# Will this change to a Trainium2 kernel pass its check?

The kernel runs 3 model parts in a row (bertb, ebf, cerebras) on the 8 cores of one Trainium2 chip. It is written with Tile and Bass and kept as a source tree under src/, which a build step joins into one file. The check builds it, runs it in the instruction-level simulator with the race detector on, and compares the outputs with a reference. The source before the change passes.

## The change

~~~diff
--- a/src/bertb/config.py
+++ b/src/bertb/config.py
@@ -4,7 +4,7 @@
 A_TOKENS, B_TOKENS = 512, 768
 A, B = 64, 96
 GROUP = {"A": 4, "B": 6}
-PARTS = (("A", 384, 2), ("B", 0, 3))
+PARTS = (("B", 0, 3), ("A", 384, 2))
 SHARD = ("core_a", "core_b")
 def shard_spec():
     by_head = (None, SHARD)
--- a/src/bertb/ffn.py
+++ b/src/bertb/ffn.py
@@ -5,23 +5,22 @@
 from src.common.types import AF, P
 from src.common.views import tile_of
 M = FF // P
-def up(ctx):
+OWN = {"A": A, "B": B}
+def up(ctx, part):
     nc, mem = ctx.nc, ctx.mem
-    cols, ring = ctx.share["b.cols"], Ring(mem, range(8))
+    cols, ring = ctx.share["b.cols"], Ring(mem, (2, 3, 6, 7))
     for m in range(M):
-        ps = ring.next(P, A + B)
-        accumulate(nc, ps[:], ((tile_of(mem["b.wup"][:, k, :], m, M), mem["b.x1T"][:, k, :]) for k in range(KT)))
-        last = nc.scalar.activation(mem["b.hid"][:, m, :], ps[:], AF.Gelu_apprx_tanh, bias=cols.col("up", m), scale=1.0)
-    return last
+        ps = ring.next(P, OWN[part])
+        accumulate(nc, ps[:], ((tile_of(mem["b.wup"][:, k, :], m, M), mem[f"b.x1T{part}"][:, k, :]) for k in range(KT)))
+        nc.scalar.activation(mem[f"b.hid{part}"][:, m, :], ps[:], AF.Gelu_apprx_tanh, bias=cols.col("up", m), scale=1.0)
 def down(ctx, part):
-    nc, mem = ctx.nc, ctx.mem
-    first, n = (0, B) if part == "B" else (B, A)
+    nc, mem, n = ctx.nc, ctx.mem, OWN[part]
     r, small = mem[f"b.r{part}"], mem[f"b.small{part}"]
-    ps = mem.bank(0 if part == "B" else 2, (n, D))
+    ps = mem.bank(0, (n, D))
     for a, size in chunks(D, 512):
-        terms = [(mem["b.hid"][:, k, first : first + n], mem["b.wdown"][:, k, a : a + size]) for k in range(M)]
+        terms = [(mem[f"b.hid{part}"][:, k, :], mem["b.wdown"][:, k, a : a + size]) for k in range(M)]
         accumulate(nc, ps[:, a : a + size], [*terms, (ctx.consts.ones[0:1, :n], mem["b.rows"][:, 1, a : a + size])])
     evac.add(nc, r[:], ps[:], r[:])
-    norms.stats(ctx, r[:], small)
+    norms.stats(ctx, r[:], small, "pool")
     norms.apply(ctx, r[:], small, (mem[f"b.y{part}"][:],), mem["b.gm"], mem["b.bm"], r[:])
 
--- a/src/bertb/plan.py
+++ b/src/bertb/plan.py
@@ -9,7 +9,7 @@
         *(Buf(f"b.w{n}", (KT, HEADS * 64), "b.in", "b.att") for n in "qkv"),
         Buf("b.bv", (HEADS * 64,), "b.in", "b.att"),
         Buf("b.raw", (32,), "b.in", "b.qkv"),
-        Buf("b.cols", (32,), "b.in", "b.up", F32),
+        Buf("b.cols", (32,), "b.in", "b.down", F32),
         Buf("b.rows", (2, D), "b.in", "b.down", parts=1),
         Buf("b.kT", (HEADS, T), "b.qkv", "b.att"),
         Buf("b.qT", (HEADS, T // 2), "b.qkv", "b.att"),
@@ -18,23 +18,24 @@
         Buf("b.part", (2, 3, 3), "b.att", "b.att", F32),
         Buf("b.top", (2, 3), "b.att", "b.att"),
         *(Buf(f"b.{n}", (384,), "b.att", "b.att", F32, parts=64) for n in ("log", "inv")),
-        Buf("b.wo", (8, D), "b.in", "b.mix"),
-        Buf("b.wup", (KT, FF), "b.in", "b.up"),
+        Buf("b.wo", (8, D), "b.in", "b.up"),
+        Buf("b.wup", (KT, FF), "b.in", "b.down"),
         Buf("b.wdown", (FF // 128, D), "b.in", "b.down"),
-        Buf("b.hid", (FF // 128, A + B), "b.up", "b.down"),
-        Buf("b.x1T", (KT, A + B), "b.mix", "b.up"),
-        *(Buf(f"b.{n}", (D,), "b.in", "b.mix", parts=B) for n in ("ga", "ba")),
+        *(Buf(f"b.{n}", (D,), "b.in", "b.up", parts=B) for n in ("ga", "ba")),
         *(Buf(f"b.{n}", (D,), "b.in", "b.down", parts=B) for n in ("gm", "bm")),
     ]
     for part, tokens, own in (("A", A_TOKENS, A), ("B", B_TOKENS, B)):
+        late = "b.down" if part == "A" else "b.up"
         out += [
-            Buf(f"b.mix{part}", (8, 2, own // 2), "b.att", "b.mix"),
-            Buf(f"b.got{part}", (2, 8, own // 2), "b.att", "b.mix"),
-            Buf(f"b.own{part}", (D,), "b.in", "b.mix", parts=own),
-            Buf(f"b.r{part}", (D,), "b.mix", "b.down", F32, parts=own),
+            Buf(f"b.mix{part}", (8, 2, own // 2), "b.att", "b.up"),
+            Buf(f"b.got{part}", (2, 8, own // 2), "b.att", "b.up"),
+            Buf(f"b.own{part}", (D,), "b.in", "b.up", parts=own),
+            Buf(f"b.r{part}", (D,), "b.mix", late, F32, parts=own),
             Buf(f"b.h{part}", (D,), "b.mix", "b.up", parts=own),
-            Buf(f"b.y{part}", (D,), "b.down", "e.merge", parts=own),
-            Buf(f"b.small{part}", (16,), "b.mix", "b.down", F32, parts=own),
+            Buf(f"b.x1T{part}", (KT, own), "b.mix", late),
+            Buf(f"b.hid{part}", (FF // 128, own), late, late),
+            Buf(f"b.y{part}", (D,), late, "e.merge", parts=own),
+            Buf(f"b.small{part}", (16,), "b.mix", late, F32, parts=own),
         ]
     return out
 
--- a/src/bertb/proj.py
+++ b/src/bertb/proj.py
@@ -10,7 +10,7 @@
     nc, mem = ctx.nc, ctx.mem
     n = B if part == "B" else A
     got, own, r, h, small = (mem[f"b.{k}{part}"] for k in ("got", "own", "r", "h", "small"))
-    ps = mem.bank(0 if part == "A" else 2, (n, D))
+    ps = mem.bank(0, (n, D))
     for a, size in chunks(D, 512):
         terms = [(ctx.consts.ones[0:1, :n], mem["b.rows"][:, 0, a : a + size])]
         for slot, parts in ((0, P), (1, 64)):
@@ -18,9 +18,8 @@
             terms += [(mine[g], mem["b.wo"][:parts, slot * 4 + g, a : a + size]) for g in range(4)]
         last = accumulate(nc, ps[:, a : a + size], terms)
     evac.add(nc, r[:], ps[:], own[:])
-    norms.stats(ctx, r[:], small)
+    norms.stats(ctx, r[:], small, "act" if part == "B" else "pool")
     norms.apply(ctx, r[:], small, (h[:], r[:]), mem["b.ga"], mem["b.ba"], r[:])
-    first = 0 if part == "B" else B
-    to_features(ctx, Ring(mem, (4 if part == "A" else 5,)), h[:], mem["b.x1T"][:, :, first : first + n], "act")
+    to_features(ctx, Ring(mem, (4 if part == "A" else 5,)), h[:], mem[f"b.x1T{part}"][:], "act")
     return last
 
--- a/src/bertb/qkv.py
+++ b/src/bertb/qkv.py
@@ -34,7 +34,7 @@
                 out = mem["b.kT"][base : base + 64, 2 * slot + base // 64, start : start + n]
                 evac.add_bias(ctx.nc, "act", out, ps[base : base + 64], cols.col(f"k{slot}", 0, 64, base))
     own = HALF * (ctx.pid % 2)
-    for start, n in ((384, 256), (0, 384)):
+    for start, n in ((0, 384), (384, 256)):
         for slot, parts in ((0, P), (1, 64)):
             ps = _project(ctx, acc, "q", slot, parts, xT[:, :, bass.ds(own + start, n)])
             for base in range(0, parts, 64):
--- a/src/common/consts.py
+++ b/src/common/consts.py
@@ -2,7 +2,7 @@
 from src.common.types import ALU, EPS, F32, P
 def buffers(first, last):
     return [Buf("k.ident", (P,), first, last), Buf("k.ones", (P,), first, last),
-            Buf("k.eps", (1,), first, last, F32), Buf("k.zeros", (4,), first, last)]
+            Buf("k.power", (1,), first, last, F32), Buf("k.eps", (1,), first, last, F32), Buf("k.zeros", (4,), first, last)]
 class Consts:
     def __init__(self, ctx):
         nc, mem = ctx.nc, ctx.mem
@@ -10,7 +10,8 @@
         nc.gpsimd.memset(self.ident[:], 0.0)
         nc.gpsimd.affine_select(out=self.ident[:], in_=self.ident[:], compare_op=ALU.not_equal, fill=1.0, base=0, pattern=[[-1, P]], channel_multiplier=1)
         nc.vector.memset(self.ones[:], 1.0)
-        self.eps, self.zeros = mem["k.eps"], mem["k.zeros"]
+        self.eps, self.zeros, self.power = mem["k.eps"], mem["k.zeros"], mem["k.power"]
+        nc.vector.memset(self.power[:], -0.5)
         nc.vector.memset(self.eps[:], EPS)
         nc.vector.memset(self.zeros[:], 0.0)
 
--- a/src/common/norms.py
+++ b/src/common/norms.py
@@ -1,7 +1,7 @@
 from src.common.order import follow
 from src.common.types import AF, ALU
 CHUNK = 384
-def stats(ctx, x, small):
+def stats(ctx, x, small, root="act"):
     nc, n = ctx.nc, x.shape[0]
     width = x.shape[1]
     pieces = -(-width // CHUNK)
@@ -9,9 +9,13 @@
     for c in range(pieces):
         nc.vector.bn_stats(out=raw[:, c, :], in_=x[:, c * CHUNK : min(width, (c + 1) * CHUNK)])
     nc.vector.bn_aggr(out=small[:n, 0:2], in_=raw)
-    inverse_root(ctx, small[:n, 1:2])
-def inverse_root(ctx, var):
+    inverse_root(ctx, small[:n, 1:2], root)
+def inverse_root(ctx, var, root="act"):
     nc, n = ctx.nc, var.shape[0]
+    if root == "pool":
+        nc.gpsimd.tensor_tensor(out=var, in0=var, in1=ctx.consts.eps[:n, :], op=ALU.add)
+        nc.gpsimd.tensor_tensor(out=var, in0=var, in1=ctx.consts.power[:n, :], op=ALU.pow)
+        return
     nc.scalar.activation(var, var, AF.Ln, bias=ctx.consts.eps[:n, :], scale=1.0)
     nc.scalar.activation(var, var, AF.Exp, scale=-0.5)
 def tables(ctx, after=None):
--- a/src/ebf/consts.py
+++ b/src/ebf/consts.py
@@ -6,6 +6,9 @@
     nc.gpsimd.affine_select(out=flip[:], in_=flip[:], compare_op=ALU.not_equal, fill=1.0, base=1 - TILE, pattern=[[1, TILE]], channel_multiplier=1)
     nc.gpsimd.memset(mask[:], 0.0)
     nc.gpsimd.memset(mask[:, HALO : HALO + T], 1.0)
+def edges_of_gathered(ctx):
+    ctx.nc.gpsimd.memset(ctx.mem["e.xh"][:, 0], 0.0)
+    ctx.nc.gpsimd.memset(ctx.mem["e.xh"][:, 9], 0.0)
 def diagonals(ctx):
     nc, cols, diag = ctx.nc, ctx.share["t.cols"], ctx.mem["e.diag"]
     for i in range(cols.n):
--- a/src/ebf/norm.py
+++ b/src/ebf/norm.py
@@ -10,9 +10,7 @@
 def gather(ctx, y):
     nc, mem = ctx.nc, ctx.mem
     small, xn, xnT, xh = mem["e.small"], mem["e.xn"], mem["e.xnT"], mem["e.xh"]
-    nc.gpsimd.memset(xh[:, 0], 0.0)
-    nc.gpsimd.memset(xh[:, 9], 0.0)
-    norms.stats(ctx, y[:], small)
+    norms.stats(ctx, y[:], small, "pool")
     norms.center(ctx, y[:], small, xn[:])
     to_features(ctx, Ring(mem, (4,)), xn[:], xnT[:].rearrange("p k (u m) -> p k u m", m=GROUP), "dve", true_order)
     exchange.all_gather(ctx, xh[:, 1:9], xnT[:], "R p k t -> S p R k t")
--- a/src/ebf/plan.py
+++ b/src/ebf/plan.py
@@ -8,8 +8,8 @@
         Buf("e.raw", (112,), "b.in", "b.mix"),
         Buf("e.cols", (112,), "b.in", "e.down", F32),
         Buf("t.raw", (120,), "b.in", "b.mix"),
-        Buf("t.cols", (120,), "b.in", "b.up", F32),
-        Buf("e.diag", ((TAPS + MERGE_TAPS) * m, 128), "b.up", "e.merge"),
+        Buf("t.cols", (120,), "b.in", "e.in", F32),
+        Buf("e.diag", ((TAPS + MERGE_TAPS) * m, 128), "e.x", "e.merge"),
         Buf("e.flip", (TILE,), "b.in", "e.att"),
         Buf("e.mask", (WIN + 8 * OWN,), "b.in", "e.merge"),
         Buf("e.bias", (HEADS, TILES, T), "b.mix", "e.att", parts=TILE),
@@ -19,13 +19,13 @@
         Buf("e.win1", (KT, GATE), "b.att", "e.in"),
         Buf("e.win0", (KT, GATE), "b.mix", "e.in"),
         Buf("e.wo", (8, D), "e.x", "e.mix"),
-        Buf("e.wout", (m, D), "b.down", "e.conv"),
+        Buf("e.wout", (m, D), "e.x", "e.conv"),
         Buf("e.wmerge", (m, D), "e.x", "e.merge"),
         Buf("e.wmup", (KT, MUP), "e.qkv", "e.up"),
         Buf("e.wmdown", (MUP // 128, D), "e.qkv", "e.down"),
         Buf("e.xn", (D,), "b.down", "e.x", parts=OWN),
         Buf("e.xnT", (KT, OWN), "b.down", "e.in"),
-        Buf("e.xh", (10, KT, OWN), "b.down", "e.in"),
+        Buf("e.xh", (10, KT, OWN), "b.mix", "e.in"),
         Buf("e.edge", (KT, 8), "e.x", "e.x"),
         Buf("e.ha", (KT, T), "e.x", "e.att"),
         Buf("e.hq", (KT, 8 * Q), "e.x", "e.qkv"),
--- a/src/schedule.py
+++ b/src/schedule.py
@@ -33,20 +33,23 @@
     stage(ctx)
     b_att.run(ctx)
     stage(ctx)
-    for part in "AB":
+    for part in "BA":
         b_proj.send(ctx, part)
     for name in ("e.cols", "t.cols", "c.cols"):
         ctx.share[name].convert(ctx)
     e_consts.early(ctx)
-    b_proj.run(ctx, "A")
+    e_consts.edges_of_gathered(ctx)
+    stage(ctx)
     landed = b_proj.run(ctx, "B")
     e_loads.w_in(ctx, 0, landed)
     e_loads.attention(ctx, landed)
-    norms.tables(ctx, b_ffn.up(ctx))
-    e_consts.diagonals(ctx)
+    b_ffn.up(ctx, "B")
+    b_proj.run(ctx, "A")
+    b_ffn.down(ctx, "B")
+    stage(ctx)
+    e_norm.gather(ctx, ctx.mem["b.yB"])
     e_loads.output(ctx, None)
-    b_ffn.down(ctx, "B")
-    e_norm.gather(ctx, ctx.mem["b.yB"])
+    b_ffn.up(ctx, "A")
     b_ffn.down(ctx, "A")
     stage(ctx)
 def ebf(ctx):
@@ -55,6 +58,7 @@
     e_qkv.prepare(ctx)
     e_loads.merge(ctx, landed)
     e_norm.all_tokens(ctx)
+    e_consts.diagonals(ctx)
     e_local.expand(ctx, 1)
     e_local.center(ctx)
     last = e_local.expand(ctx, 0)
~~~

## Review

The diff moves stages, splits b.hid and b.x1T per part, reorders parts and adds a pow root on gpsimd. Which stage calls and stage names does src/schedule.py hold before the change, and how many stage calls are there?

~~~text
$ cat -n src/schedule.py | sed -n '1,80p'
1	from contextlib import ExitStack
2	from src.bertb import attention as b_att, ffn as b_ffn, loads as b_loads, output as b_out, plan as b_plan, proj as b_proj, qkv as b_qkv
3	from src.cerebras import attention as c_att, ffn as c_ffn, loads as c_loads, norm as c_norm, pick as c_pick, plan as c_plan, proj as c_proj, qkv as c_qkv
4	from src.common import consts, norms
5	from src.common.arena import Arena
6	from src.common.context import Ctx
7	from src.common.order import stage
8	from src.common.stream import Stream
9	from src.ebf import attention as e_att, consts as e_consts, ffn as e_ffn, loads as e_loads, local as e_local, merge as e_merge, norm as e_norm, plan as e_plan, qkv as e_qkv
10	STAGES = (*b_plan.STAGES, *e_plan.STAGES, *c_plan.STAGES)
11	def buffers():
12	    return [*consts.buffers(STAGES[0], STAGES[-1]), *b_plan.buffers(), *e_plan.buffers(), *c_plan.buffers()]
13	def run(tc, ins, outs):
14	    with ExitStack() as stack:
15	        mem = Arena(tc, stack, buffers(), STAGES)
16	        ctx = Ctx(tc, {k: v[:] for k, v in ins.items()}, [o[:] for o in outs], mem, tc.nc.partition_id())
17	        ctx.stream = Stream(ctx)
18	        ctx.consts = consts.Consts(ctx)
19	        bert(ctx)
20	        ebf(ctx)
21	        cerebras(ctx)
22	def bert(ctx):
23	    b_loads.first(ctx)
24	    b_qkv.prepare(ctx)
25	    b_loads.second(ctx)
26	    e_loads.vectors(ctx)
27	    c_loads.vectors(ctx)
28	    b_loads.third(ctx)
29	    ctx.share["b.cols"].convert(ctx, "act")
30	    norms.tables(ctx)
31	    b_qkv.run(ctx)
32	    e_loads.w_in(ctx, 1)
33	    stage(ctx)
34	    b_att.run(ctx)
35	    stage(ctx)
36	    for part in "AB":
37	        b_proj.send(ctx, part)
38	    for name in ("e.cols", "t.cols", "c.cols"):
39	        ctx.share[name].convert(ctx)
40	    e_consts.early(ctx)
41	    b_proj.run(ctx, "A")
42	    landed = b_proj.run(ctx, "B")
43	    e_loads.w_in(ctx, 0, landed)
44	    e_loads.attention(ctx, landed)
45	    norms.tables(ctx, b_ffn.up(ctx))
46	    e_consts.diagonals(ctx)
47	    e_loads.output(ctx, None)
48	    b_ffn.down(ctx, "B")
49	    e_norm.gather(ctx, ctx.mem["b.yB"])
50	    b_ffn.down(ctx, "A")
51	    stage(ctx)
52	def ebf(ctx):
53	    e_norm.own_window(ctx)
54	    landed = e_norm.edges(ctx)
55	    e_qkv.prepare(ctx)
56	    e_loads.merge(ctx, landed)
57	    e_norm.all_tokens(ctx)
58	    e_local.expand(ctx, 1)
59	    e_local.center(ctx)
60	    last = e_local.expand(ctx, 0)
61	    for part in "BA":
62	        b_out.send(ctx, part, landed)
63	    e_loads.ffn(ctx, last)
64	    norms.tables(ctx, last)
65	    e_local.normalize(ctx)
66	    e_qkv.run(ctx)
67	    for part in "BA":
68	        b_out.store(ctx, part)
69	    stage(ctx)
70	    e_att.run(ctx)
71	    stage(ctx)
72	    e_att.send(ctx)
73	    e_local.convolve(ctx)
74	    e_local.project(ctx)
75	    landed = e_merge.attention_output(ctx)
76	    c_loads.first(ctx, landed)
77	    c_loads.second(ctx, landed)
78	    c_att.mask(ctx)
79	    c_pick.make(ctx)
80	    e_merge.run(ctx, ctx.mem["b.yB"])
~~~

The diff changes buffer lifetimes by stage name. The stage call sits at src/schedule.py lines 33, 35, 51, 69 and 71 among the lines read, and line 5 there imports Arena from src/common/arena.py. How does the arena place buffers and banks, and what does it refuse?

~~~text
$ cat -n src/common/arena.py | sed -n '1,73p'
1	from dataclasses import dataclass
2	from random import Random
3	from src.common.types import BF16, F32, P, size_of
4	SBUF_BYTES = 212_800
5	BANK_BYTES = 2048
6	TRIES = 400
7	BANKS = 8
8	@dataclass(frozen=True)
9	class Buf:
10	    name: str
11	    free: tuple
12	    first: str
13	    last: str
14	    dtype: object = BF16
15	    parts: int = P
16	    @property
17	    def nbytes(self):
18	        n = size_of(self.dtype)
19	        for f in self.free:
20	            n *= f
21	        return -(-n // 32) * 32
22	def assign(bufs, stages):
23	    at = {s: i for i, s in enumerate(stages)}
24	    spans = {b.name: (at[b.first], at[b.last]) for b in bufs}
25	    assert len(spans) == len(bufs) and all(a <= b for a, b in spans.values())
26	    order, dice, worst = sorted(bufs, key=lambda b: (-b.nbytes, b.name)), Random(1), None
27	    for _ in range(TRIES):
28	        offsets, worst = _place(order, spans)
29	        if worst is None:
30	            return offsets
31	        order.remove(worst)
32	        order.insert(dice.randrange(max(1, len(order) // 2)), worst)
33	    raise AssertionError(f"arena: {worst.name} ({worst.nbytes} B) does not fit in {worst.first}..{worst.last}")
34	def _place(order, spans):
35	    placed, offsets = [], {}
36	    for b in order:
37	        first, last = spans[b.name]
38	        spot = 0
39	        for low, high, a, z in sorted(placed):
40	            if a <= last and first <= z:
41	                if spot + b.nbytes <= low:
42	                    break
43	                spot = max(spot, high)
44	        if spot + b.nbytes > SBUF_BYTES:
45	            return None, b
46	        placed.append((spot, spot + b.nbytes, first, last))
47	        offsets[b.name] = spot
48	    return offsets, None
49	class Arena:
50	    def __init__(self, tc, stack, bufs, stages):
51	        self.offsets = assign(bufs, stages)
52	        self.bufs = {b.name: b for b in bufs}
53	        self.sbuf = stack.enter_context(tc.sbuf_pool(name="arena", bufs=1))
54	        self.psum = stack.enter_context(tc.psum_pool(name="banks", bufs=1))
55	        self.tiles, self.count = {}, 0
56	    def __getitem__(self, name):
57	        if name not in self.tiles:
58	            b = self.bufs[name]
59	            self.tiles[name] = self.sbuf.tile([b.parts, *b.free], b.dtype, name=name.replace(".", "_"), offset=self.offsets[name])
60	        return self.tiles[name]
61	    def fresh(self, name):
62	        self.tiles.pop(name, None)
63	        return self[name]
64	    def bank(self, first, shape, dtype=F32):
65	        self.count += 1
66	        return self.psum.tile(list(shape), dtype, name=f"bank{first}_{self.count}", offset=first * BANK_BYTES)
67	class Ring:
68	    def __init__(self, arena, slots):
69	        self.arena, self.slots, self.turn = arena, list(slots), 0
70	    def next(self, *shape, dtype=F32):
71	        slot = self.slots[self.turn % len(self.slots)]
72	        self.turn += 1
73	        return self.arena.fresh(slot) if isinstance(slot, str) else self.arena.bank(slot, shape, dtype)
~~~

The arena shares bytes by stage spans (arena.py lines 36-48). The lifetimes in src/bertb/plan.py are given by stage names. Which names does STAGES hold there, and in what order?

~~~text
$ cat -n src/bertb/plan.py | sed -n '1,39p'
1	from src.bertb.config import A, A_TOKENS, B, B_TOKENS, D, FF, GROUP, HEADS, KT, T
2	from src.common.arena import Buf
3	from src.common.types import F32
4	STAGES = ("b.in", "b.qkv", "b.att", "b.mix", "b.up", "b.down")
5	def buffers():
6	    out = [
7	        *(Buf(f"b.x{part}{half}", (m // 2, D), "b.in", "b.qkv") for half in range(2) for part, m in GROUP.items()),
8	        Buf("b.xT", (KT, T), "b.in", "b.att"),
9	        *(Buf(f"b.w{n}", (KT, HEADS * 64), "b.in", "b.att") for n in "qkv"),
10	        Buf("b.bv", (HEADS * 64,), "b.in", "b.att"),
11	        Buf("b.raw", (32,), "b.in", "b.qkv"),
12	        Buf("b.cols", (32,), "b.in", "b.up", F32),
13	        Buf("b.rows", (2, D), "b.in", "b.down", parts=1),
14	        Buf("b.kT", (HEADS, T), "b.qkv", "b.att"),
15	        Buf("b.qT", (HEADS, T // 2), "b.qkv", "b.att"),
16	        Buf("b.v", (T // 128, HEADS, 128), "b.qkv", "b.att"),
17	        *(Buf(f"b.pT{i}", (T // 128, 384), "b.att", "b.att") for i in range(2)),
18	        Buf("b.part", (2, 3, 3), "b.att", "b.att", F32),
19	        Buf("b.top", (2, 3), "b.att", "b.att"),
20	        *(Buf(f"b.{n}", (384,), "b.att", "b.att", F32, parts=64) for n in ("log", "inv")),
21	        Buf("b.wo", (8, D), "b.in", "b.mix"),
22	        Buf("b.wup", (KT, FF), "b.in", "b.up"),
23	        Buf("b.wdown", (FF // 128, D), "b.in", "b.down"),
24	        Buf("b.hid", (FF // 128, A + B), "b.up", "b.down"),
25	        Buf("b.x1T", (KT, A + B), "b.mix", "b.up"),
26	        *(Buf(f"b.{n}", (D,), "b.in", "b.mix", parts=B) for n in ("ga", "ba")),
27	        *(Buf(f"b.{n}", (D,), "b.in", "b.down", parts=B) for n in ("gm", "bm")),
28	    ]
29	    for part, tokens, own in (("A", A_TOKENS, A), ("B", B_TOKENS, B)):
30	        out += [
31	            Buf(f"b.mix{part}", (8, 2, own // 2), "b.att", "b.mix"),
32	            Buf(f"b.got{part}", (2, 8, own // 2), "b.att", "b.mix"),
33	            Buf(f"b.own{part}", (D,), "b.in", "b.mix", parts=own),
34	            Buf(f"b.r{part}", (D,), "b.mix", "b.down", F32, parts=own),
35	            Buf(f"b.h{part}", (D,), "b.mix", "b.up", parts=own),
36	            Buf(f"b.y{part}", (D,), "b.down", "e.merge", parts=own),
37	            Buf(f"b.small{part}", (16,), "b.mix", "b.down", F32, parts=own),
38	        ]
39	    return out
~~~

The diff changes four lines of src/ebf/plan.py. Which buffers and stages does that file hold, and with what first and last stage?

~~~text
$ cat -n src/ebf/plan.py | sed -n '1,58p'
1	from src.common.arena import Buf
2	from src.common.types import F32
3	from src.ebf.config import D, GATE, HEADS, KT, MERGE_TAPS, MUP, OWN, PAIR, Q, T, TAPS, TILE, TILES, WIN
4	STAGES = ("e.x", "e.in", "e.qkv", "e.att", "e.conv", "e.mix", "e.merge", "e.up", "e.down")
5	def buffers():
6	    m = GATE // 128
7	    out = [
8	        Buf("e.raw", (112,), "b.in", "b.mix"),
9	        Buf("e.cols", (112,), "b.in", "e.down", F32),
10	        Buf("t.raw", (120,), "b.in", "b.mix"),
11	        Buf("t.cols", (120,), "b.in", "b.up", F32),
12	        Buf("e.diag", ((TAPS + MERGE_TAPS) * m, 128), "b.up", "e.merge"),
13	        Buf("e.flip", (TILE,), "b.in", "e.att"),
14	        Buf("e.mask", (WIN + 8 * OWN,), "b.in", "e.merge"),
15	        Buf("e.bias", (HEADS, TILES, T), "b.mix", "e.att", parts=TILE),
16	        *(Buf(f"e.w{n}", (KT, HEADS * 64), "b.mix", "e.att") for n in "qkv"),
17	        Buf("e.rows", (2, D), "b.in", "e.down", parts=1),
18	        Buf("e.bv", (HEADS * 64,), "b.in", "e.att"),
19	        Buf("e.win1", (KT, GATE), "b.att", "e.in"),
20	        Buf("e.win0", (KT, GATE), "b.mix", "e.in"),
21	        Buf("e.wo", (8, D), "e.x", "e.mix"),
22	        Buf("e.wout", (m, D), "b.down", "e.conv"),
23	        Buf("e.wmerge", (m, D), "e.x", "e.merge"),
24	        Buf("e.wmup", (KT, MUP), "e.qkv", "e.up"),
25	        Buf("e.wmdown", (MUP // 128, D), "e.qkv", "e.down"),
26	        Buf("e.xn", (D,), "b.down", "e.x", parts=OWN),
27	        Buf("e.xnT", (KT, OWN), "b.down", "e.in"),
28	        Buf("e.xh", (10, KT, OWN), "b.down", "e.in"),
29	        Buf("e.edge", (KT, 8), "e.x", "e.x"),
30	        Buf("e.ha", (KT, T), "e.x", "e.att"),
31	        Buf("e.hq", (KT, 8 * Q), "e.x", "e.qkv"),
32	        Buf("e.hg", (KT, WIN), "e.x", "e.in"),
33	        Buf("e.both", (2 * m, WIN), "e.in", "e.conv"),
34	        Buf("e.kT", (2, T), "e.qkv", "e.att"),
35	        Buf("e.qT", (HEADS, 8 * Q), "e.qkv", "e.att"),
36	        Buf("e.v", (T // 128, HEADS, 128), "e.qkv", "e.att"),
37	        *(Buf(f"e.p{i}", (T,), "e.att", "e.att", parts=TILE) for i in range(4)),
38	        *(Buf(f"e.pT{i}", (T // 128, 8 * Q), "e.att", "e.att") for i in range(2)),
39	        Buf("e.peak", (4,), "e.att", "e.att", F32),
40	        *(Buf(f"e.{n}", (8 * Q,), "e.att", "e.att", F32, parts=64) for n in ("log", "inv")),
41	        Buf("e.mix", (8, 2, Q), "e.att", "e.merge"),
42	        Buf("e.got", (8, 2, Q), "e.att", "e.mix"),
43	        Buf("e.cen", (m, WIN), "e.in", "e.conv"),
44	        Buf("e.sq", (m, WIN), "e.in", "e.qkv"),
45	        Buf("e.rstd", (WIN,), "e.qkv", "e.qkv"),
46	        Buf("e.var", (WIN,), "e.qkv", "e.qkv", F32),
47	        Buf("e.z", (m, PAIR), "e.conv", "e.conv"),
48	        Buf("e.pair", (2 * KT, PAIR), "e.conv", "e.merge"),
49	        Buf("e.sum", (2 * KT, OWN), "e.merge", "e.merge"),
50	        Buf("e.hid", (MUP // 128, OWN), "e.up", "e.down"),
51	        Buf("e.hT", (KT, OWN), "e.merge", "e.up"),
52	        Buf("e.h", (D,), "e.merge", "e.up", parts=OWN),
53	        Buf("e.r", (D,), "e.merge", "e.down", F32, parts=OWN),
54	        Buf("e.t", (D,), "e.merge", "e.merge", F32, parts=OWN),
55	        Buf("e.y", (2, D), "e.down", "c.up", parts=OWN),
56	        Buf("e.small", (16,), "b.down", "e.down", F32, parts=OWN),
57	    ]
58	    return out + [Buf(f"e.{n}", (D,), "e.x", "e.merge", parts=OWN) for n in ("gm", "bm")]
~~~

The diff moves reads of b.wo and b.wup, and the call e_loads.output, in time. Which queue and which follow does src/ebf/loads.py use for w_in, attention and output?

~~~text
$ cat -n src/ebf/loads.py | sed -n '1,57p'
1	import concourse.bass as bass
2	from src.common.params import Columns, repeated
3	from src.common.types import BF16, P
4	from src.common.views import by_rows, column, heads_then_rest, spread
5	from src.ebf.config import GATE, HEADS, KT, Q, T, TILES
6	PADDED = 1540
7	def vectors(ctx):
8	    ins, stream, mem = ctx.ins, ctx.stream, ctx.mem
9	    b = lambda n: ins[f"ebf_{n}"]
10	    views = {n: spread(b(n)) for n in ("g_a", "b_a", "g_g", "b_g", "b_o", "g_s", "b_s", "b_out", "b_mup")}
11	    views |= {"b_in": spread(b("b_in")[:GATE]), "b_in_value": spread(b("b_in")[GATE:])}
12	    for n in "qk":
13	        views |= {f"{n}0": column(b(f"b_{n}")[:P]), f"{n}1": column(b(f"b_{n}")[P:])}
14	    taps = {"taps": b("taps").rearrange("j (p m) -> p j m", p=P)}
15	    taps |= {f"merge{h}": b("merge_taps")[:, h * 768 : (h + 1) * 768].rearrange("j (p m) -> p j m", p=P) for h in range(2)}
16	    for name, columns in (("e", Columns(ctx, "e", views)), ("t", Columns(ctx, "t", taps))):
17	        ctx.share[f"{name}.cols"] = columns
18	        columns.load(ctx)
19	    stream.load(mem["e.rows"], [(mem["e.rows"][:, i, :], b(n).unsqueeze(0)) for i, n in enumerate(("b_merge", "b_mdown"))])
20	    stream.load(mem["e.bv"], [repeated(mem["e.bv"], b("b_v"))])
21	    nc, q = ctx.nc, ctx.nc.gpsimd
22	    box = ctx.share["pos_bias"] = nc.dram_tensor("pos_bias_padded", [HEADS, PADDED], BF16)
23	    zeros = ctx.consts.zeros[:HEADS, :]
24	    q.dma_start(out=box[:, 0:1], in_=zeros[:, 0:1])
25	    q.dma_start(out=box[:, 1536:PADDED], in_=zeros)
26	    q.dma_start(out=box[:, 1:1536], in_=b("pos_bias"))
27	def w_in(ctx, half, after=None):
28	    tile, view = ctx.mem[f"e.win{half}"], by_rows(ctx.ins["ebf_w_in"])
29	    ctx.stream.load(tile, [(tile[:], view[:, :, half * GATE : (half + 1) * GATE])], after)
30	def attention(ctx, after):
31	    mem, box, parity, pieces = ctx.mem, ctx.share["pos_bias"], ctx.pid % 2, []
32	    for n in "kqv":
33	        weight(ctx, f"e.w{n}", f"ebf_w_{n}", after)
34	    for head in range(HEADS):
35	        for s in range(2):
36	            rows = box[head : head + 1, bass.ds(Q + 2 * Q * s - 2 * s - Q * parity, 1394)]
37	            view = bass.AP(tensor=rows.tensor, offset=rows.offset, ap=[[1, Q], [192, TILES], [1, T]])
38	            pieces.append((mem["e.bias"][s * Q : (s + 1) * Q, head, :, :], view))
39	    ctx.stream.load(mem["e.bias"], pieces, after)
40	def output(ctx, after):
41	    weight(ctx, "e.wout", "ebf_w_out", after)
42	def merge(ctx, after):
43	    upper, lower = heads_then_rest(ctx.ins["ebf_w_o"])
44	    wo = ctx.mem["e.wo"]
45	    ctx.stream.load(wo, [(wo[:, 0:4, :], upper), (wo[:64, 4:8, :], lower)], after)
46	    view = ctx.ins["ebf_w_merge"].rearrange("(h p k) n -> p h k n", h=2, k=KT)
47	    tile = ctx.mem["e.wmerge"]
48	    ctx.stream.load(tile, [(tile[:, h * KT : (h + 1) * KT, :], view[:, h]) for h in range(2)], after)
49	    for n in ("gm", "bm"):
50	        ctx.stream.load(ctx.mem[f"e.{n}"], [repeated(ctx.mem[f"e.{n}"], ctx.ins[f"ebf_{n[0]}_{n[1:]}"])], after)
51	def ffn(ctx, after):
52	    weight(ctx, "e.wmup", "ebf_w_mup", after)
53	    weight(ctx, "e.wmdown", "ebf_w_mdown", after)
54	def weight(ctx, name, key, after=None, pieces=1):
55	    tile, view = ctx.mem[name], by_rows(ctx.ins[key])
56	    n = view.shape[1] // pieces
57	    ctx.stream.load(tile, [(tile[:, i * n : (i + 1) * n, :], view[:, i * n : (i + 1) * n, :]) for i in range(pieces)], after)
~~~

A main hazard is e.wout: planned from e.x in the diff but loaded in the b.down stage before up A. Which sizes does src/bertb/config.py give?

~~~text
$ cat -n src/bertb/config.py | sed -n '1,13p'
1	T, D, FF = 1280, 768, 3072
2	HEADS, HD = 3, 64
3	KT = D // 128
4	A_TOKENS, B_TOKENS = 512, 768
5	A, B = 64, 96
6	GROUP = {"A": 4, "B": 6}
7	PARTS = (("A", 384, 2), ("B", 0, 3))
8	SHARD = ("core_a", "core_b")
9	def shard_spec():
10	    by_head = (None, SHARD)
11	    spec = {f"bertb_w_{n}": by_head for n in "qkv"}
12	    spec |= {f"bertb_b_{n}": (SHARD,) for n in "qkv"}
13	    return spec
~~~

Hazards named: e.wout bytes shared with b.down tenants, ALU.pow on the Pool engine. Which sizes does src/ebf/config.py give for the placement?

~~~text
$ cat -n src/ebf/config.py | sed -n '1,20p'
1	T, D, FF, GATE, MUP = 768, 768, 3072, 1536, 1536
2	HEADS, HD = 3, 64
3	KT = D // 128
4	OWN = 96
5	GROUP = 6
6	HALO = 4
7	WIN = OWN + 2 * HALO
8	PAIR = OWN + 2
9	Q = 49
10	TILE = 2 * Q
11	TILES = 4
12	XH = 828
13	TAPS, MERGE_TAPS = 7, 3
14	SHARD = ("core_a", "core_b")
15	def shard_spec():
16	    by_head = (None, SHARD)
17	    spec = {f"ebf_w_{n}": by_head for n in "qkv"}
18	    spec |= {f"ebf_b_{n}": (SHARD,) for n in "qkv"}
19	    spec["ebf_pos_bias"] = (SHARD, None)
20	    return spec
~~~

The placement in arena.py lines 33-48 counts the cerebras buffers too. Which buffers and spans does src/cerebras/plan.py hold?

~~~text
$ cat -n src/cerebras/plan.py | sed -n '1,41p'
1	from src.cerebras.config import COLS, D, HM, KH, KT, OWN, PACK, SLOTS, T, TILES
2	from src.common.arena import Buf
3	from src.common.types import F32
4	STAGES = ("c.x", "c.qkv", "c.att", "c.proj", "c.norm", "c.up", "c.down", "c.out")
5	def buffers():
6	    return [
7	        *(Buf(f"c.w{n}", (KT, 256), "e.conv", "c.qkv") for n in "qkv"),
8	        Buf("c.wup", (KT, HM * 128), "e.conv", "c.up"),
9	        Buf("c.wo", (KT, COLS), "e.mix", "c.proj"),
10	        Buf("c.wdown", (HM, D), "e.mix", "c.down"),
11	        Buf("c.raw", (64,), "b.in", "b.mix"),
12	        Buf("c.cols", (64,), "b.in", "c.up", F32),
13	        Buf("c.bv", (256,), "e.mix", "c.qkv"),
14	        Buf("c.rows", (2, COLS), "b.in", "c.out", parts=1),
15	        Buf("c.mask", (384,), "e.mix", "c.att"),
16	        Buf("c.xn", (768,), "e.down", "c.x", parts=OWN),
17	        Buf("c.xnT", (KH, OWN), "e.down", "c.qkv"),
18	        Buf("c.xh", (8, KH, OWN), "e.down", "c.x"),
19	        Buf("c.hT", (KT, SLOTS * OWN), "c.x", "c.qkv"),
20	        Buf("c.kT", (2, T), "c.qkv", "c.att"),
21	        Buf("c.qT", (2, T), "c.qkv", "c.att"),
22	        Buf("c.v", (TILES, 2, 128), "c.qkv", "c.att"),
23	        *(Buf(f"c.p{i}", (T,), "c.att", "c.att") for i in range(3)),
24	        *(Buf(f"c.pT{i}", (TILES, 128), "c.att", "c.att") for i in range(3)),
25	        *(Buf(f"c.peak{i}", (3,), "c.att", "c.att", F32) for i in range(3)),
26	        Buf("c.mix", (3, 128), "c.att", "c.norm"),
27	        Buf("c.got", (8, 3, 128), "c.att", "c.proj"),
28	        Buf("c.x3", (8, COLS), "e.down", "c.proj", parts=OWN),
29	        Buf("c.pick", (2 * 128 + OWN,), "e.merge", "c.proj", parts=OWN),
30	        Buf("c.res", (TILES, COLS), "c.proj", "c.out", F32),
31	        Buf("c.pack", (TILES, PACK), "c.proj", "c.up", F32),
32	        Buf("c.all", (8, TILES, PACK), "c.proj", "c.norm", F32),
33	        Buf("c.small", (TILES, 2), "c.norm", "c.norm", F32),
34	        Buf("c.x2", (TILES, D), "c.norm", "c.norm"),
35	        Buf("c.h2T", (KT, T), "c.norm", "c.up"),
36	        Buf("c.hid", (HM, T), "c.up", "c.down"),
37	        Buf("c.part", (TILES, D), "c.down", "c.out"),
38	        *(Buf(f"c.sums{t}", (8, COLS), "c.down", "c.out") for t in range(TILES)),
39	        *(Buf(f"c.y{t}", (COLS,), "c.out", "c.out") for t in range(TILES)),
40	        *(Buf(f"c.ys{t}", (D,), "c.down", "c.out") for t in range(TILES)),
41	    ]
~~~

The new root in norms.py runs tensor_tensor with ALU.pow on the gpsimd engine. Which lines of lib/concourse accept or refuse pow there?

~~~text
$ grep -rnE '\bpow\b' lib/concourse
(library or docs, not printed)
~~~

pow is listed for the Pool engine alone in lib/concourse/numerics/gpsimd.py lines 55 and 99, so that hazard closes. The sizes place e.wout near b.down tenants, but the cerebras sizes are open. Which COLS, HM, KT, D and T does src/cerebras/config.py set?

~~~text
$ cat -n src/cerebras/config.py | sed -n '1,22p'
1	T, D, FF, HALF = 256, 1536, 6144, 768
2	HD = 128
3	KH = HALF // 128
4	KT = D // 128
5	TILES = T // 128
6	COLS = D // 8
7	HID = FF // 8
8	HM = HID // 128
9	SLOTS, OWN, GROUP = 3, 96, 6
10	SCALE = 0.088388348
11	MASKED = -1e30
12	PACK = COLS // 2 + 6
13	PAIR, CORE = ("core_a", "core_b"), ("core_a", "core_b", "hbm")
14	def unit_of(head, tile):
15	    g, j = divmod(head, 3)
16	    return {(0, 0): (2 * g, 0), (1, 0): (2 * g, 1), (2, 0): (2 * g + 1, 1), (0, 1): (2 * g, 2), (1, 1): (2 * g + 1, 0), (2, 1): (2 * g + 1, 2)}[j, tile]
17	def shard_spec():
18	    spec = {f"cerebras_w_{n}": (None, PAIR) for n in "qkv"}
19	    spec |= {f"cerebras_b_{n}": (PAIR,) for n in "qkv"}
20	    spec |= {f"cerebras_w_{n}": (None, CORE) for n in ("o", "up")}
21	    spec |= {f"cerebras_b_{n}": (CORE,) for n in ("o", "up", "down")}
22	    return spec | {"cerebras_w_down": (CORE, None)}
~~~

src/cerebras/config.py lines 1-12 give T 256, D 1536, COLS 192, HM 6, KT 12. The arena makes tiles at a given offset inside one pool (arena.py line 59). Which lines of docs/ describe release, offsets, overlap or deadlock of Tile's slots?

~~~text
$ grep -rnE 'offset=.*(tile|pool)|(tile|slot|pool).*(overlap|deadlock|released|release)' docs
(library or docs, not printed)
~~~

The docs search pointed to 02-tile.md lines 48 to 61 on overlapping tile offsets. What does the page say of an older or newer tile on shared bytes that is used later in program order?

~~~text
$ cat -n docs/trainium-docs/programming-models/02-tile.md | sed -n '46,92p'
(library or docs, not printed)
~~~

02-tile.md says that a new tile's first write waits for the last use of tiles written earlier on its bytes. e.wout first-fits at 30720, on b.wdown and b.wup. The question now is whether the check accepts the early e.wout load and the other moves.

## Verdict

1. The change splits up per part as down already was, puts B first, moves diagonals to ebf, and uses a Pool root.
2. Weightiest risk: e.wout is planned from e.x but loaded in b.down before up A (src/ebf/loads.py 40-41). By first fit (arena.py 33-48), e.diag ends at 30720 and c.wup (from stage e.conv) likely starts at 49152, so e.wout (12*768*2 = 18432 bytes) likely lies at 30720-49152, on b.wdown (0-36864) and b.wup (36864-73728). Both were written earlier. 02-tile.md says the first write waits for their last use, in up A and down A. Neither reads e.wout. b.hidA, written later, spans b.down with both weights and cannot lie there.
3. PSUM banks now reused (0, 1, 2, 3, 6, 7) are fresh tiles in program order (arena.py 64-66).
4. ALU.pow exists on Pool (numerics/gpsimd.py 55).

Forecast: passes.

## The check

~~~text
tile_stack_bertb_ebf_cerebras.py: 45 modules, 1699 lines
Relative error of output 0 in the simulator: 2.595e-03
Relative error of output 1 in the simulator: 4.678e-03
Relative error of output 2 in the simulator: 5.329e-03
1 passed
~~~

## What the pass rests on

The changed kernel passes, with output errors from 2.595e-03 to 5.329e-03. The buffer choice in question is the span of e.xh, whose memsets moved ahead of a new stage barrier. How do the stubs of Tile in lib/concourse/tile_rust.pyi describe no_sync_barrier?

~~~text
$ grep -rnE no_sync_barrier lib/concourse
(library or docs, not printed)
~~~

The memsets of e.xh stand in edges_of_gathered, before the new stage call. Which plan line now holds e.xh, and which lines name b.ga, b.ba and own, candidates for its bytes if the span began at b.down?

~~~text
$ grep -rnE '"e\.xh"|"ga", "ba"|b\.own|edges_of_gathered|stage\(ctx\)|b_proj\.run' src
src/ebf/norm.py:12:    small, xn, xnT, xh = mem["e.small"], mem["e.xn"], mem["e.xnT"], mem["e.xh"]
src/ebf/norm.py:23:    xh, edge = mem["e.xh"], mem["e.edge"]
src/ebf/norm.py:33:    xh, parity = mem["e.xh"], ctx.pid % 2
src/ebf/consts.py:9:def edges_of_gathered(ctx):
src/ebf/consts.py:10:    ctx.nc.gpsimd.memset(ctx.mem["e.xh"][:, 0], 0.0)
src/ebf/consts.py:11:    ctx.nc.gpsimd.memset(ctx.mem["e.xh"][:, 9], 0.0)
src/ebf/plan.py:28:        Buf("e.xh", (10, KT, OWN), "b.mix", "e.in"),
src/schedule.py:33:    stage(ctx)
src/schedule.py:35:    stage(ctx)
src/schedule.py:41:    e_consts.edges_of_gathered(ctx)
src/schedule.py:42:    stage(ctx)
src/schedule.py:43:    landed = b_proj.run(ctx, "B")
src/schedule.py:47:    b_proj.run(ctx, "A")
src/schedule.py:49:    stage(ctx)
src/schedule.py:54:    stage(ctx)
src/schedule.py:73:    stage(ctx)
src/schedule.py:75:    stage(ctx)
src/schedule.py:89:    stage(ctx)
src/common/order.py:7:def stage(ctx):
src/bertb/plan.py:24:        *(Buf(f"b.{n}", (D,), "b.in", "b.up", parts=B) for n in ("ga", "ba")),
src/bertb/plan.py:32:            Buf(f"b.own{part}", (D,), "b.in", "b.up", parts=own),
src/bertb/loads.py:34:    for n in ("ga", "ba", "gm", "bm"):
src/bertb/loads.py:44:        m, tile = GROUP[part], ctx.mem[f"b.own{part}"]
~~~

The grep showed e.xh at src/ebf/plan.py line 28, a stage call right after the memsets (schedule.py lines 41-42), and b.ga, b.ba and own kept to b.up. The earlier grep of lib/concourse pointed to tile_rust.pyi lines 823-824 for no_sync_barrier. What does the comment above it say the barrier orders?

~~~text
$ cat -n lib/concourse/tile_rust.pyi | sed -n '805,826p'
(library or docs, not printed)
~~~

The comment in tile_rust.pyi says that, within one basic block, what was traced before the barrier stays ahead of what follows it on each engine, with no waits added. If a strict barrier comes later, loops, branches and block() sections that follow that strict barrier are no longer covered, and no_sync_barrier has to be called anew after it. In a tile_critical body the call has no effect. The memsets stand before that barrier and run A after it. The open question is whether a later planned start of e.xh lets the memsets wait for users behind the barrier.

The span of e.xh from b.mix keeps its bytes apart from the tiles used until b.up. Started at b.down, e.xh likely shares bytes with b.ga, b.ba or b.ownA, loaded earlier and last used in b_proj.run of A (schedule.py line 47). The memsets of edges_of_gathered (line 41) must then wait for that last use, while the stage call of line 42 keeps them ahead of it. Tile's scheduler should find the cycle and refuse the kernel with a deadlock at the build.

~~~diff
--- a/src/ebf/plan.py
+++ b/src/ebf/plan.py
@@ -25,7 +25,7 @@
         Buf("e.wmdown", (MUP // 128, D), "e.qkv", "e.down"),
         Buf("e.xn", (D,), "b.down", "e.x", parts=OWN),
         Buf("e.xnT", (KT, OWN), "b.down", "e.in"),
-        Buf("e.xh", (10, KT, OWN), "b.mix", "e.in"),
+        Buf("e.xh", (10, KT, OWN), "b.down", "e.in"),
         Buf("e.edge", (KT, 8), "e.x", "e.x"),
         Buf("e.ha", (KT, T), "e.x", "e.att"),
         Buf("e.hq", (KT, 8 * Q), "e.x", "e.qkv"),
~~~

Deadlock at the build, in the text of Tile's scheduler: the memsets of e.xh wait for the release of tiles on its bytes that are last used behind the stage barrier.

~~~text
tile_stack_bertb_ebf_cerebras.py: 45 modules, 1699 lines
E   concourse.bass_interp.DeadlockException: Deadlock detected!
E   Tile e_xh_1105 (needed by I-1106, InstMemset from src/ebf/consts.py:10) is waiting for a slot of tag 'offset=159744 bytes=11520 bufs=1 align_bytes=32' of pool 'arena' (bufs=1); live tiles on the bytes of that tag's free slots: b_ba_222, b_ga_217, b_gotB_1082.
E   If tiles on the same bytes must be live at the same time, give one of them other bytes, for example with offset= or a larger ring window.
Core 0 deadlocked waiting for tile slot e_xh_1105 (space=SB, bytes=1474560, tag=Some("offset=159744 bytes=11520 bufs=1 align_bytes=32_arena_95")) in I-1106
Core 0 deadlocked waiting for tile slot e_xh_1105 (space=SB, bytes=1474560, tag=Some("offset=159744 bytes=11520 bufs=1 align_bytes=32_arena_95")) in I-1107
(cores stuck: [0]; every core's waits and its program are in check.log)
1 failed
~~~

## Why

The change moves the two memsets of e.xh ahead of a new stage call in src/schedule.py and starts the span of e.xh in src/ebf/plan.py at b.mix; this kernel passed. With only that start set to b.down, Tile's scheduler stopped the build: e.xh waited for bytes at offset 159744, where b.ba, b.ga and b.gotB were live. Their last reads stand behind the stage call, b.gotB in b_proj.run of B, b.ga and b.ba in that of A. The runs isolate this span, but not the early load of e.wout, the Pool root or the order of PARTS. In these runs the kernel passed when the span of e.xh began at b.mix, and deadlocked at the build when it began at b.down and tiles on its bytes were still read behind the stage call that follows the memsets.

Read before the verdict: src/schedule.py:1-80, src/common/arena.py:1-73, src/bertb/plan.py:1-39, src/ebf/plan.py:1-58, src/ebf/loads.py:1-57, src/bertb/config.py:1-13, src/ebf/config.py:1-20, src/cerebras/plan.py:1-41, src/cerebras/config.py:1-22, docs/trainium-docs/programming-models/02-tile.md:46-92.
